# Will this change to a Trainium2 kernel pass its check?

The kernel runs 4 model parts in a row (deberta, fastc, griffin, zamba) on the 8 cores of one Trainium2 chip. It is written with Tile and Bass and kept as a source tree under src/, which a build step joins into one file. The check builds it, runs it in the instruction-level simulator with the race detector on, and compares the outputs with a reference. The source before the change passes.

## The change

~~~diff
--- a/src/deberta/mix.py
+++ b/src/deberta/mix.py
@@ -49,7 +49,7 @@
     bias = lambda out, cols: pe.matmul(out, lhsT=g.c.pick[:, B_O, 0:ROWS], rhs=d.flat[:, cols], start=False, stop=cols is RIGHT)
     bias(outs[0], LEFT)
     wide(g, picked, spread_a, spread_d)
-    clock.keep(g, 6, 16)
+    clock.keep(g, 6, 22)
     pe.wait_ge(spread_a, 3)
     pe.wait_ge(spread_d, 3)
     for out, cols in zip(outs, (LEFT, RIGHT)):
--- a/src/fastc/attend.py
+++ b/src/fastc/attend.py
@@ -1,6 +1,6 @@
 from src.common import clock, softmax, stream
 from src.common.window import OWN, ROWS
-from src.fastc.config import D, E, HEADS, KC, STREAM
+from src.fastc.config import D, E, HEADS, KC, STREAM, piece_of
 from src.fastc.plan import FLAT, W_MID
 def run(g):
     f, arena = g.fastc, g.arena
@@ -10,20 +10,20 @@
     scaled = g.sem.pool[0]
     w = stream.slot(g, W_MID)
     done = {
-        (scored, HEADS): [f.qz[:], f.kts[:], g.c.ones[:]],
+        (scored, HEADS): [f.qz[:], *(t[:] for t in f.kts), g.c.ones[:]],
         (raised, HEADS): arena.held(0, 2),
         (moved, HEADS): [*arena.held(4)],
         (kept, HEADS): [*arena.held(5)],
         (scaled, HEADS - 1): [f.stat[:], g.c.eye2[:]],
         (turned, 2 * HEADS): [f.p[:], f.diag[:]],
-        (mixed, HEADS): [f.vs[:], f.pt[:]],
+        (mixed, HEADS): [*(t[:] for t in f.vs), f.pt[:]],
         (stored, 1): arena.held(6),
         (summed, 1): [f.mixt[:], f.flat[:], g.c.pick[:], w[:], *arena.held(STREAM)],
         (peaked, HEADS): [],
         (inverted, HEADS + 1): [f.stat[:], g.c.eye2[:]],
     }
     with g.tc.tile_critical(name="fc_attend", done=done):
-        clock.keep(g, 6, 22)
+        clock.keep(g, 6, 4)
         score(g, 0, scored, raised)
         for s in range(HEADS + 3):
             if s + 1 < HEADS:
@@ -47,11 +47,10 @@
     pe, f = g.nc.tensor, g.fastc
     if h >= 2:
         pe.wait_ge(raised, h - 1)
+    i, at = piece_of(h // 2)
     for j in range(2):
-        keys = f.kts[:, j * 4 : j * 4 + 4, h // 2 * OWN : (h // 2 + 1) * OWN]
+        keys = f.kts[i][:, j * 4 : j * 4 + 4, at * OWN : (at + 1) * OWN]
         last = pe.matmul(g.arena.pair(h % 2, 384)[0:ROWS, j, :], lhsT=f.qz[:, h, :], rhs=keys, start=True, stop=True)
-        if h == j == 0:
-            stream.arrived(g, last)
     last.then_inc(scored, 1)
 def keep(g, h, turned, mixed, kept, moved):
     f = g.fastc
@@ -66,8 +65,12 @@
     pe.wait_ge(moved, h + 1)
     pe.wait_ge(kept, h + 1)
     out = g.arena.bank(6)[h % 2 * E : h % 2 * E + E, h // 2 * ROWS : (h // 2 + 1) * ROWS]
+    i, at = piece_of(h // 2)
     for r in range(8):
-        last = pe.matmul(out, lhsT=f.vs[:, r, h * E : (h + 1) * E], rhs=f.pt[:, h % 2, r, :], start=r == 0, stop=r == 7)
+        values = f.vs[i][:, r, at * 2 * E + h % 2 * E : at * 2 * E + h % 2 * E + E]
+        last = pe.matmul(out, lhsT=values, rhs=f.pt[:, h % 2, r, :], start=r == 0, stop=r == 7)
+        if r == 0 and h == 4:
+            stream.arrived(g, last)
     last.then_inc(mixed, 1)
 def project(g, mixed, stored, summed):
     nc, f, w = g.nc, g.fastc, stream.slot(g, W_MID)
--- a/src/fastc/config.py
+++ b/src/fastc/config.py
@@ -1,9 +1,12 @@
 T, D, HEADS, E, F = 768, 512, 8, 64, 2048
 KC, FC = D // 128, F // 128
 TAPS, REACH = 9, 4
+PIECES = ((0, 1), (1, 1), (2, 2))
 EPS = 1e-5
 EPS2 = 4 * EPS
 STREAM = 7
+def piece_of(chunk):
+    return next((i, chunk - first) for i, (first, count) in enumerate(PIECES) if chunk < first + count)
 def spec(every, pair):
     return {}
 
--- a/src/fastc/load.py
+++ b/src/fastc/load.py
@@ -39,6 +39,6 @@
                 nc.vector.tensor_scalar(f.taps[:, j, k, :], g.c.eye[:], f.cols[:, at : at + 1], None, vectors.MULT).then_inc(tapped, 1)
 def clear(g):
     f = g.fastc
-    for t in (f.qz[:], f.u[:, :, 0:REACH], f.u[:, :, REACH + ROWS :], f.vs[OWN:P, :, :], f.pt[OWN:P, :, :, :]):
+    for t in (f.qz[:], f.u[:, :, 0:REACH], f.u[:, :, REACH + ROWS :], *(v[OWN:P, :, :] for v in f.vs), f.pt[OWN:P, :, :, :]):
         g.nc.gpsimd.memset(t, 0.0)
 
--- a/src/fastc/plan.py
+++ b/src/fastc/plan.py
@@ -27,10 +27,16 @@
     "qk": (5408, [ROWS, 2, D], BF16),
     "by": (7456, [ROWS, 2, D], F32),
     "qz": (41696, [P, HEADS, ROWS], BF16),
-    "own": (13056, [P, KC, OWN], BF16),
+    "own0": (13056, [P, OWN], BF16),
+    "own1": (13248, [P, OWN], BF16),
+    "own2": (13440, [P, 2 * OWN], BF16),
     "v": (13824, [ROWS, D], BF16),
-    "kts": (14848, [P, 8, KC * OWN], BF16),
-    "vs": (43424, [P, 8, D], BF16),
+    "kts0": (14848, [P, 8, OWN], BF16),
+    "kts1": (16384, [P, 8, OWN], BF16),
+    "kts2": (17920, [P, 8, 2 * OWN], BF16),
+    "vs0": (43424, [P, 8, P], BF16),
+    "vs1": (45472, [P, 8, P], BF16),
+    "vs2": (47520, [P, 8, 2 * P], BF16),
     "p": (29184, [ROWS, 3, T], BF16),
     "diag": (33792, [ROWS, 2, ROWS], BF16),
     "pt": (51616, [P, 2, 8, ROWS], BF16),
@@ -42,6 +48,8 @@
     "t": (7456, [ROWS, D], F32),
     "y": (56000, [ROWS, D], BF16),
 }
+def pieces(f):
+    f.own, f.kts, f.vs = [f.own0, f.own1, f.own2], [f.kts0, f.kts1, f.kts2], [f.vs0, f.vs1, f.vs2]
 def loads(ins):
     w = lambda n: ins["fastc_w_" + n]
     out = {}
--- a/src/fastc/project.py
+++ b/src/fastc/project.py
@@ -1,94 +1,90 @@
 from concourse import mybir
-from src.common import spread, stream
+from src.common import clock, spread, stream
 from src.common.arena import BF16
 from src.common.window import MINE, ROWS
-from src.fastc.config import D, EPS2, KC, STREAM
-from src.fastc.half import fed, norm, norm_done
+from src.fastc.config import D, EPS2, KC, PIECES, STREAM
+from src.fastc.half import HALVES, fed, norm, norm_done
 from src.fastc.plan import FLAT, W_PW2, W_QKV, WIDE
 ALU = mybir.AluOpType
 Q, K, V = range(3)
-def keys(g):
+def run(g):
     nc, f, arena = g.nc, g.fastc, g.arena
-    made, turned = g.sem.pe[:2]
-    filed = g.sem.act[0]
-    spun = g.sem.dve[0]
+    made, turned, picked = g.sem.pe[:3]
+    filed, spread_a = g.sem.act[:2]
+    spun, doubled = g.sem.dve[:2]
     total = arena.bank(STREAM)[0:ROWS, :]
-    w = stream.slot(g, W_QKV)
+    w, w_pw2 = stream.slot(g, W_QKV), stream.slot(g, W_PW2)
     done = norm_done(g, f.ht) | {
-        (made, 2): [f.ht[:], w[:], f.flat[:], g.c.pick[:], *arena.held(STREAM)],
-        (spun, 4): [f.by[:], f.turn[:], *arena.held(0)],
-        (turned, 1): [f.qk[:]],
-        (filed, 2): [f.own[:], f.v[:], *arena.held(0, 6)],
+        (made, 3): [f.ht[:], w[:], f.flat[:], g.c.pick[:], *arena.held(STREAM)],
+        (spun, 16): [f.by[:], f.turn[:], *arena.held(0, 2)],
+        (turned, 4): [f.qk[:], g.c.eye[:]],
+        (filed, 1): [f.own0[:]],
+        (filed, 2): [f.own1[:]],
+        (filed, 3): [f.own2[:], *arena.held(5, 6)],
+        (filed, 4): [f.v[:]],
+        (filed, 8): [f.qz[:], *arena.held(0, 1, 3)],
+        (doubled, 1): [w_pw2[:]],
+        (picked, 2): [g.deberta.flat[:]],
+        (spread_a, 2): [f.wide[:], *arena.held(4, 6)],
     }
-    with g.tc.tile_critical(name="fc_keys", done=done):
+    done = {key: held for key, held in done.items() if key != (g.sem.norm.flipped, 2)} | {(g.sem.norm.flipped, 2): [f.cen[:], g.c.ones[:]]}
+    with g.tc.tile_critical(name="fc_project", done=done):
         norm(g, 0, total, None, EPS2, "g_a", "b_a", f.ht)
         make(g, K, 0, made, fed(g))
+        make(g, Q, 2, made, None)
+        for n, bank in ((K, 0), (Q, 2)):
+            for half in range(2):
+                spin(g, n, half, bank, (made, 1 + (n == Q)), spun)
+        outs = [turn(g, K, half, (6, 5)[half], (spun, 4 * half + 4), turned) for half in range(2)]
+        for i, (first, count) in enumerate(PIECES):
+            half = first * 2 // KC
+            nc.scalar.wait_ge(turned, 1 + half)
+            src = outs[half][:, first % 2 : first % 2 + count, MINE]
+            nc.scalar.copy(f.own[i][:].rearrange("p (k t) -> p k t", k=count), src).then_inc(filed, 1)
         make(g, V, 1, made, None)
-        spin(g, K, 0, (made, 1), spun)
-        nc.scalar.wait_ge(made, 2)
+        nc.scalar.wait_ge(made, 3)
         nc.scalar.copy(f.v[:], arena.bank(1)[0:ROWS, :]).then_inc(filed, 1)
-        out = turn(g, K, 6, (spun, 4), turned)
-        nc.scalar.wait_ge(turned, 1)
-        nc.scalar.copy(f.own[:], out[:, :, MINE]).then_inc(filed, 1)
-def queries(g):
-    nc, f, arena = g.nc, g.fastc, g.arena
-    made, turned = g.sem.pe[:2]
-    filed = g.sem.act[0]
-    spun, doubled = g.sem.dve[:2]
-    picked, spread_a = g.sem.pe[2], g.sem.act[1]
-    w, w_pw2 = stream.slot(g, W_QKV), stream.slot(g, W_PW2)
-    done = {
-        (doubled, 1): [w_pw2[:]],
-        (made, 1): [f.ht[:], w[:], f.flat[:], g.c.pick[:]],
-        (spun, 4): [f.by[:], f.turn[:], *arena.held(2)],
-        (turned, 1): [f.qk[:], g.c.eye[:]],
-        (filed, 2): [f.qz[:], *arena.held(5)],
-        (picked, 2): [g.deberta.flat[:]],
-        (spread_a, 2): [f.wide[:], *arena.held(0, 4)],
-    }
-    with g.tc.tile_critical(name="fc_queries", done=done):
-        make(g, Q, 2, made, None)
-        spin(g, Q, 2, (made, 1), spun)
-        out = turn(g, Q, 5, (spun, 4), turned)
-        nc.scalar.wait_ge(turned, 1)
-        for i in range(2):
-            lanes = slice(i * 64, i * 64 + 64)
-            nc.scalar.copy(f.qz[lanes, i::2, :], out[lanes]).then_inc(filed, 1)
-        pieces = [(i, slice(0, D), bank, 0) for i, bank in zip(WIDE.values(), (0, 4))]
-        outs = [("act", arena.bank(bank)[0:ROWS, :], f.wide[0:ROWS, i, :], i + 1) for i, bank in enumerate((0, 4))]
+        for half in range(2):
+            out = turn(g, Q, half, (3, 0)[half], (spun, 4 * half + 12), turned)
+            nc.scalar.wait_ge(turned, 3 + half)
+            for i in range(2):
+                lanes = slice(i * 64, i * 64 + 64)
+                nc.scalar.copy(f.qz[lanes, 4 * half + i : 4 * half + 4 : 2, :], out[lanes, :, :]).then_inc(filed, 1)
+        nc.vector.tensor_scalar(w_pw2[:, 0 : KC * D], w_pw2[:, 0 : KC * D], 2.0, None, ALU.mult).then_inc(doubled, 1)
+        pieces = [(i, slice(0, D), bank, 0) for i, bank in zip(WIDE.values(), (4, 6))]
+        outs = [("act", arena.bank(bank)[0:ROWS, :], f.wide[0:ROWS, i, :], i + 1) for i, bank in enumerate((4, 6))]
+        nc.tensor.wait_ge(filed, 3)
         spread.rows(g, g.deberta.flat, pieces, outs, picked, spread_a, None)
-        nc.vector.tensor_scalar(w_pw2[:, 0 : KC * D], w_pw2[:, 0 : KC * D], 2.0, None, ALU.mult).then_inc(doubled, 1)
+        clock.keep(g, 5, 8)
 def make(g, n, bank, made, waits):
     pe, f, w = g.nc.tensor, g.fastc, stream.slot(g, W_QKV)
     out = g.arena.bank(bank)[0:ROWS, :]
-    bias = lambda: pe.matmul(out, lhsT=g.c.pick[:, FLAT["b_" + "qkv"[n]], 0:ROWS], rhs=f.flat[:], start=n != Q, stop=n == Q)
-    if n != Q:
-        bias()
+    pe.matmul(out, lhsT=g.c.pick[:, FLAT["b_" + "qkv"[n]], 0:ROWS], rhs=f.flat[:], start=True, stop=False)
     for k in range(KC):
         if waits:
             pe.wait_ge(*waits[k])
-        last = pe.matmul(out, lhsT=f.ht[:, k, :], rhs=w[:, (n * KC + k) * D : (n * KC + k + 1) * D], start=n == Q and k == 0, stop=n != Q and k == KC - 1)
-    if n == Q:
-        stream.free(g, W_QKV, last)
-        last = bias()
+        last = pe.matmul(out, lhsT=f.ht[:, k, :], rhs=w[:, (n * KC + k) * D : (n * KC + k + 1) * D], start=False, stop=k == KC - 1)
+        if n == V and k == 0:
+            stream.free(g, W_QKV, last)
     last.then_inc(made, 1)
-def spin(g, n, bank, ready, spun):
-    dve, f = g.nc.vector, g.fastc
-    both = g.arena.bank(bank)[0:ROWS, :].rearrange("t (h e) -> t h e", e=32)
+def spin(g, n, half, bank, ready, spun):
+    dve, f, cols = g.nc.vector, g.fastc, HALVES[half]
+    both = g.arena.bank(bank)[0:ROWS, cols].rearrange("t (h e) -> t h e", e=32)
     dve.wait_ge(*ready)
     for i in range(2):
-        by = f.turn[:, 2 * (n == Q) + i, :].unsqueeze(1).to_broadcast([ROWS, 16, 32])
-        dve.tensor_tensor(f.by[:, i, :].rearrange("t (h e) -> t h e", e=32), both, by, ALU.mult).then_inc(spun, 1)
-    c, s, out = (t.rearrange("t (h s e) -> t h s e", s=2, e=32) for t in (f.by[:, 0, :], f.by[:, 1, :], f.qk[:, n, :]))
-    dve.wait_ge(spun, 2)
+        by = f.turn[:, 2 * (n == Q) + i, :].unsqueeze(1).to_broadcast([ROWS, 8, 32])
+        dve.tensor_tensor(f.by[:, i, cols].rearrange("t (h e) -> t h e", e=32), both, by, ALU.mult).then_inc(spun, 1)
+    c, s, out = (t.rearrange("t (h s e) -> t h s e", s=2, e=32) for t in (f.by[:, 0, cols], f.by[:, 1, cols], f.qk[:, n, cols]))
+    dve.wait_ge(spun, 8 * (n == Q) + 4 * half + 2)
     dve.tensor_tensor(out[:, :, 0, :], c[:, :, 0, :], s[:, :, 1, :], ALU.subtract).then_inc(spun, 1)
     dve.tensor_tensor(out[:, :, 1, :], c[:, :, 1, :], s[:, :, 0, :], ALU.add).then_inc(spun, 1)
-def turn(g, n, bank, ready, turned):
+def turn(g, n, half, bank, ready, turned):
     pe, f = g.nc.tensor, g.fastc
-    out = g.arena.bank(bank, BF16)[:, 0 : KC * ROWS].rearrange("p (k t) -> p k t", k=KC)
+    out = g.arena.bank(bank, BF16)[:, 0 : KC // 2 * ROWS].rearrange("p (k t) -> p k t", k=KC // 2)
     pe.wait_ge(*ready)
-    for k in range(KC):
-        last = pe.transpose(out[:, k, :], f.qk[:, n, k * 128 : (k + 1) * 128], g.c.eye[0:ROWS, 0:ROWS])
+    for i in range(KC // 2):
+        k = KC // 2 * half + i
+        last = pe.transpose(out[:, i, :], f.qk[:, n, k * 128 : (k + 1) * 128], g.c.eye[0:ROWS, 0:ROWS])
     last.then_inc(turned, 1)
     return out
 
--- a/src/fastc/sends.py
+++ b/src/fastc/sends.py
@@ -1,9 +1,13 @@
 from src.common.window import MINE, OWN
+from src.fastc.config import PIECES
 def keys_outs(g):
-    return [g.fastc.kts[:], g.fastc.vs[0:OWN, :, :]]
+    return [*(t[:] for t in g.fastc.kts), *(t[0:OWN, :, :] for t in g.fastc.vs)]
 def keys(g, x):
-    x.gather(0, g.fastc.own[:].rearrange("p k t -> p (k t)"), "R p f -> S p R f")
-    x.gather(1, g.fastc.v[MINE, :], "R p f -> S p R f")
+    f = g.fastc
+    for kind, i in (("k", 0), ("k", 1), ("v", 0), ("k", 2), ("v", 1), ("v", 2)):
+        first, count = PIECES[i]
+        src = f.own[i][:] if kind == "k" else f.v[MINE, first * 128 : (first + count) * 128]
+        x.gather(i + 3 * (kind == "v"), src, "R p f -> S p R f")
 def rows_outs(g):
     return [g.y_all[1][:, :, :]]
 def rows(g, x, i):
--- a/src/schedule.py
+++ b/src/schedule.py
@@ -18,6 +18,7 @@
     lay = lambda name, consts, at, plan: g.arena.lay(name, shift(consts, at) | shift(plan, work), WORK)
     g.deberta = lay("de", de_plan.CONSTS, 0, de_plan.WORK)
     g.fastc = lay("fc", fc_plan.CONSTS, fc_at, fc_plan.WORK)
+    fc_plan.pieces(g.fastc)
     g.griffin = lay("gr", gr_plan.CONSTS, gr_at, gr_plan.WORK)
     g.zamba = lay("za", za_plan.CONSTS, 0, za_plan.WORK)
     dram = lambda name, shape: g.nc.dram_tensor(name, shape, BF16)
@@ -59,15 +60,15 @@
     tables.fetch(g, ACT.Exp)
     fc_load.late(g)
     za_load.run(g)
-    with Exchange(g.tc, fc_sends.keys_outs(g) + de_sends.rows_outs(g)) as x:
-        fc_project.keys(g)
+    with Exchange(g.tc, fc_sends.keys_outs(g)) as x:
+        fc_project.run(g)
         fc_sends.keys(g, x)
-        de_sends.rows(g, x, 2)
-    fc_project.queries(g)
     fc_attend.run(g)
     stream.feed(g, 15, 22, 2)
     tables.fetch(g, ACT.Sigmoid)
     fc_conv.run(g)
+    with Exchange(g.tc, de_sends.rows_outs(g)) as x:
+        de_sends.rows(g, x, 0)
     stream.feed(g, 23, 24)
     fc_half.run(g, 2)
     stream.feed(g, 25, 27)
~~~

## Review

The diff reorders the fastc projection, splits the gathered keys and values into three pieces each, and moves the deberta rows exchange. In what order do the sections and exchanges run around the projection?

~~~text
$ cat -n src/schedule.py | sed -n '1,80p'
1	from concourse import mybir
2	from src.common import stream, tables
3	from src.common.arena import BF16, WORK
4	from src.common.consts import Consts
5	from src.common.exchange import Exchange
6	from src.common.window import OWN
7	from src.deberta import attend as de_attend, ffn as de_ffn, load as de_load, mix as de_mix, plan as de_plan, project as de_project, sends as de_sends
8	from src.fastc import attend as fc_attend, close as fc_close, conv as fc_conv, half as fc_half, load as fc_load, plan as fc_plan, project as fc_project, sends as fc_sends
9	from src.griffin import enter as gr_enter, load as gr_load, mlp as gr_mlp, plan as gr_plan, recur as gr_recur, rows as gr_rows, sends as gr_sends
10	from src.zamba import close as za_close, enter as za_enter, load as za_load, mix as za_mix, plan as za_plan, sends as za_sends
11	ACT = mybir.ActivationFunctionType
12	def place(g):
13	    g.loads = de_plan.loads(g.ins) | fc_plan.loads(g.ins) | gr_plan.loads(g.ins)
14	    shift = lambda plan, by: {n: (at + by, *rest) for n, (at, *rest) in plan.items()}
15	    fc_at = max(de_plan.END, za_plan.END)
16	    gr_at = fc_at + fc_plan.END
17	    work = gr_at + gr_plan.END
18	    lay = lambda name, consts, at, plan: g.arena.lay(name, shift(consts, at) | shift(plan, work), WORK)
19	    g.deberta = lay("de", de_plan.CONSTS, 0, de_plan.WORK)
20	    g.fastc = lay("fc", fc_plan.CONSTS, fc_at, fc_plan.WORK)
21	    g.griffin = lay("gr", gr_plan.CONSTS, gr_at, gr_plan.WORK)
22	    g.zamba = lay("za", za_plan.CONSTS, 0, za_plan.WORK)
23	    dram = lambda name, shape: g.nc.dram_tensor(name, shape, BF16)
24	    g.y_all = [dram("y0_all", [8, OWN, 768]), dram("y1_all", [8, OWN, 512]), dram("y2_all", [512, 8, 128])]
25	def run(g):
26	    place(g)
27	    g.c = Consts(g.nc, g.arena)
28	    g.c.index()
29	    de_load.first(g)
30	    g.c.made()
31	    g.loads |= za_plan.loads(g.ins, g.c.pid)
32	    de_load.slots(g)
33	    de_load.run(g)
34	    deberta(g)
35	    fastc(g)
36	    griffin(g)
37	    zamba(g)
38	def deberta(g):
39	    de_project.run(g)
40	    g.c.turned()
41	    fc_load.run(g)
42	    with Exchange(g.tc, de_sends.heads_outs(g)) as x:
43	        de_attend.run(g)
44	        de_sends.heads(g, x)
45	    stream.sent(g, 1.0)
46	    g.c.picks()
47	    fc_load.clear(g)
48	    gr_load.clear(g)
49	    tables.fetch(g, ACT.Gelu_apprx_tanh)
50	    de_mix.run(g)
51	    stream.feed(g, 5, 11)
52	    fc_load.prepare(g)
53	    de_ffn.run(g)
54	    stream.feed(g, 12, 14)
55	    gr_load.run(g)
56	    tables.fetch(g, ACT.Silu)
57	def fastc(g):
58	    fc_half.run(g, 1)
59	    tables.fetch(g, ACT.Exp)
60	    fc_load.late(g)
61	    za_load.run(g)
62	    with Exchange(g.tc, fc_sends.keys_outs(g) + de_sends.rows_outs(g)) as x:
63	        fc_project.keys(g)
64	        fc_sends.keys(g, x)
65	        de_sends.rows(g, x, 2)
66	    fc_project.queries(g)
67	    fc_attend.run(g)
68	    stream.feed(g, 15, 22, 2)
69	    tables.fetch(g, ACT.Sigmoid)
70	    fc_conv.run(g)
71	    stream.feed(g, 23, 24)
72	    fc_half.run(g, 2)
73	    stream.feed(g, 25, 27)
74	def griffin(g):
75	    gr_load.prepare(g)
76	    tables.fetch(g, ACT.Gelu_apprx_tanh)
77	    with Exchange(g.tc, gr_sends.u_outs(g) + fc_sends.rows_outs(g)) as x:
78	        fc_close.run(g)
79	        gr_enter.scale(g)
80	        gr_enter.run(g)
~~~

Where does src/fastc/plan.py place each tile, and which stream pieces does fastc load?

~~~text
$ cat -n src/fastc/plan.py | sed -n '1,55p'
1	from src.common.arena import BF16, F32, P
2	from src.common.stream import cols, rows
3	from src.common.window import OWN, ROWS
4	from src.fastc.config import D, FC, HEADS, KC, REACH, T, TAPS
5	COLS = {n: KC * i for i, n in enumerate(("g_f1", "b_f1", "g_a", "b_a", "g_c", "b_c", "g_dw", "b_dw", "g_f2", "b_f2"))}
6	TAP = 10 * KC
7	COLS |= {"b_f1up": TAP + TAPS * KC, "b_f2up": TAP + TAPS * KC + FC, "b_pw1": TAP + TAPS * KC + 2 * FC}
8	NCOLS = COLS["b_pw1"] + 2 * KC
9	FLAT = {n: i for i, n in enumerate(("b_f1down", "b_q", "b_k", "b_v", "b_f2down", "b_o", "b_pw2"))}
10	WIDE = {"g_out": 2, "b_out": 3}
11	F1_UP, F1_DOWN, W_QKV, W_MID, W_PW2, F2_UP, F2_DOWN = 8, 10, 12, 13, 14, 15, 17
12	CONSTS = {
13	    "rows": (0, [P, P], BF16),
14	    "cols": (256, [P, NCOLS], F32),
15	    "flat": (736, [P, D], BF16),
16	    "wide": (1760, [P, 2, D], BF16),
17	    "turn": (3808, [ROWS, 4, 32], BF16),
18	    "taps": (4096, [P, TAPS, KC, P], BF16),
19	}
20	END = 13312
21	WORK = {
22	    "cen": (0, [ROWS, D], BF16),
23	    "ht": (1024, [P, KC, ROWS], BF16),
24	    "hid": (1888, [P, FC, ROWS], BF16),
25	    "bn": (5344, [ROWS, 1, 6], F32),
26	    "mv": (5376, [ROWS, 4], F32),
27	    "qk": (5408, [ROWS, 2, D], BF16),
28	    "by": (7456, [ROWS, 2, D], F32),
29	    "qz": (41696, [P, HEADS, ROWS], BF16),
30	    "own": (13056, [P, KC, OWN], BF16),
31	    "v": (13824, [ROWS, D], BF16),
32	    "kts": (14848, [P, 8, KC * OWN], BF16),
33	    "vs": (43424, [P, 8, D], BF16),
34	    "p": (29184, [ROWS, 3, T], BF16),
35	    "diag": (33792, [ROWS, 2, ROWS], BF16),
36	    "pt": (51616, [P, 2, 8, ROWS], BF16),
37	    "stat": (37536, [ROWS, HEADS, 4], F32),
38	    "mixt": (37664, [P, KC, ROWS], BF16),
39	    "gate": (38528, [P, KC, ROWS], F32),
40	    "u": (55072, [P, KC, ROWS + 2 * REACH], BF16),
41	    "u2": (11552, [P, KC, ROWS], BF16),
42	    "t": (7456, [ROWS, D], F32),
43	    "y": (56000, [ROWS, D], BF16),
44	}
45	def loads(ins):
46	    w = lambda n: ins["fastc_w_" + n]
47	    out = {}
48	    for n, up, down in ((1, F1_UP, F1_DOWN), (2, F2_UP, F2_DOWN)):
49	        for i in range(2):
50	            out[up + i] = [(0, cols(w(f"f{n}up"), 1024 * i, 1024))]
51	            out[down + i] = [(0, rows(w(f"f{n}down"), 8 * i, 8 * i + 8))]
52	    out[W_QKV] = [(n * KC * D, rows(w(c), 0, KC)) for n, c in enumerate("qkv")]
53	    out[W_MID] = [(0, rows(w("pw1"), 0, KC)), (KC * 2 * D, rows(w("o"), 0, KC))]
54	    out[W_PW2] = [(0, rows(w("pw2"), 0, KC))]
55	    return out
~~~

The schedule imports Exchange from src/common/exchange.py. What do its lines hold?

~~~text
$ grep -rnE . src/common/exchange.py
1:GROUP = [list(range(8))]
2:class Exchange:
3:    def __init__(self, tc, outs):
4:        self.outs, self.context = outs, tc.collective(replica_groups=GROUP, shared_outs=list(outs), sems=len(outs))
5:    def __enter__(self):
6:        self.cc = self.context.__enter__()
7:        return self
8:    def __exit__(self, *error):
9:        return self.context.__exit__(*error)
10:    def scatter(self, i, src, pattern, view=None):
11:        self._send(i, src, view, rearrange=pattern)
12:    def gather(self, i, src, pattern, view=None):
13:        self._send(i, src, view, repeat=pattern)
14:    def _send(self, i, src, view, **pattern):
15:        out = self.outs[i] if view is None else view
16:        inc = self.cc.remote_dma_broadcast_einops(out, src, remote_sem=self.cc.sems[i], **pattern)
17:        self.cc.wait_inc(self.cc.sems[i], inc, acquire=[self.outs[i]])
~~~

How do free, arrived, feed and slot in src/common/stream.py count?

~~~text
$ cat -n src/common/stream.py | sed -n '1,59p'
1	from types import SimpleNamespace
2	from src.common.arena import BF16, P, WEIGHTS, recut
3	UNIT = 2048
4	TURNS = 8
5	PLACES = (
6	    (0, 2, ()), (2, 3, ()), (5, 3, ()), (8, 3, ()), (11, 3, ()), (14, 3, ()),
7	    (17, 3, ()), (20, 3, ()), (23, 2, ()), (25, 2, ()), (0, 2, (0,)), (2, 2, (1,)),
8	    (4, 3, (1, 2)), (7, 3, (2, 3)), (10, 1, (3,)), (11, 2, (4,)), (13, 2, (4, 5)), (15, 2, (5,)),
9	    (17, 2, (6,)), (19, 3, (6, 7)), (22, 3, (7, 8)), (0, 3, (10, 11)), (3, 3, (11, 12)), (6, 2, (12, 13)),
10	    (8, 3, (13, 14)), (11, 3, (15, 16)), (14, 3, (16, 17)), (17, 2, (18,)), (19, 2, (19,)), (21, 2, (19, 20)),
11	    (23, 4, (9, 20)), (0, 4, (21, 22)), (4, 2, (22,)), (6, 2, (23,)),
12	)
13	def ring(nc, tc, arena):
14	    put = lambda n, first, units: arena.put(f"load{n}", [P, units * UNIT], BF16, WEIGHTS[0] + first * UNIT * 2)
15	    return SimpleNamespace(
16	        slots=[put(n, first, units) for n, (first, units, _) in enumerate(PLACES)],
17	        landed=[tc.alloc_semaphore(f"landed{i}") for i in range(TURNS)],
18	        freed=[tc.alloc_semaphore(f"freed{i}") for i in range(TURNS)],
19	        calm=tc.alloc_semaphore("calm"),
20	    )
21	def slot(g, n):
22	    return g.ring.slots[n]
23	def feed(g, first, last, calm=0):
24	    for n in range(first, last + 1):
25	        load(g, n, g.loads[n], calm)
26	def free(g, n, reader):
27	    reader.then_inc(g.ring.freed[n % TURNS], 1)
28	def sent(g, us):
29	    sp, issued = g.nc.sync, g.sem.pool[3]
30	    with g.tc.tile_critical(name="sent", done={(issued, 1): []}):
31	        g.nc.gpsimd.nop().then_inc(issued, 1)
32	        sp.wait_ge(issued, 1)
33	        sp.nop(cycle_cnt=int(us * 1200))
34	def arrived(g, first):
35	    first.then_inc(g.ring.calm, 1)
36	def load(g, n, pieces, calm):
37	    sp, tensor = g.nc.sync, slot(g, n)
38	    landed = g.ring.landed[n % TURNS]
39	    with g.tc.tile_critical(name=f"load{n}", done={(landed, 16 * len(pieces)): [tensor[:]]}):
40	        if calm:
41	            sp.wait_ge(g.ring.calm, calm)
42	        for m in PLACES[n][2]:
43	            sp.wait_ge(g.ring.freed[m % TURNS], m // TURNS + 1)
44	        for first, view, *rest in pieces:
45	            lane, step = rest or (0, view.shape[-1])
46	            out = tensor[lane : lane + view.shape[0], first : first + 1]
47	            runs = [[step, view.shape[1]]] if len(view.shape) == 3 else []
48	            sp.dma_start(out=recut(out, [out.ap[0], *runs, [1, view.shape[-1]]]), in_=view).then_inc(landed, 16)
49	def rows(w, lo, hi):
50	    return w[lo * P : hi * P, :].rearrange("(k p) n -> p k n", p=P)
51	def cols(w, at, n):
52	    return w[:, at : at + n].rearrange("(k p) n -> p k n", p=P)
53	def rows_inner(w):
54	    return w[:, :].rearrange("(p k) n -> p k n", p=P)
55	def bring(g, name, sem, queue, items):
56	    done = {(sem, 16 * len(items)): list({out.tensor.name: g.arena.whole(out) for out, _ in items}.values())}
57	    with g.tc.tile_critical(name=name, done=done):
58	        for out, view in items:
59	            queue.dma_start(out=out, in_=view).then_inc(sem, 16)
~~~

Sizes of own, kts and vs pieces add up to the old ends if OWN is 96. Hazards named: the source of the deberta rows overwritten before its later send; the early free of W_QKV; calm and the later arrival; banks 0, 3, 4, 5, 6; the merged counts; collective semaphores. What do the deberta sends hold?

~~~text
$ grep -rnE . src/deberta/sends.py
1:from src.common.arena import recut
2:from src.common.window import MINE, OWN, ROWS
3:from src.deberta.config import D
4:def heads_outs(g):
5:    return [g.deberta.mixr[:]]
6:def heads(g, x):
7:    mixt = g.deberta.mixt[:, 0:ROWS]
8:    x.scatter(0, recut(mixt, [mixt.ap[0], [OWN, 8], [1, ROWS]]), "R p S a -> S p R a")
9:def rows_outs(g):
10:    return [g.y_all[0][:, :, 0:D]]
11:def rows(g, x, i):
12:    x.gather(i, g.deberta.y[MINE, :], "R p f -> S R p f")
~~~

The earlier lines did not show the deberta layout. Where do the deberta work tiles lie against the fastc tiles?

~~~text
$ cat -n src/deberta/plan.py | sed -n '1,55p'
1	from src.common.arena import BF16, F32, P
2	from src.common.stream import cols, rows
3	from src.common.window import LEFT, RIGHT, ROWS
4	from src.deberta.config import D, E, FC, KC, T
5	B_O, B_DOWN = 0, 1
6	WIDE = {"g_a": 2, "b_a": 3, "g_m": 4, "b_m": 5}
7	B_Q, B_K, B_V, G_A, B_A, B_UP = 0, 1, 2, 3, 9, 15
8	COLS = 39
9	W_QKV, W_O, W_UP, W_DOWN = 0, 1, 2, 5
10	CONSTS = {
11	    "rows": (0, [40, P], BF16),
12	    "cols": (256, [P, 40], F32),
13	    "far_a": (416, [P, 1408], BF16),
14	    "far_b": (3232, [P, 1024], BF16),
15	    "flat": (5280, [P, D], BF16),
16	    "wide": (6816, [P, 4, D], BF16),
17	    "xr": (12960, [ROWS, D], BF16),
18	}
19	END = 14496
20	WORK = {
21	    "x0": (0, [P, 2, D], BF16),
22	    "x1": (3072, [P, 2, D], BF16),
23	    "x2": (6144, [P, 2, D], BF16),
24	    "pt": (0, [P, 2, 6, 384], BF16),
25	    "xt": (9216, [P, KC, T], BF16),
26	    "hid": (9216, [P, FC, ROWS], BF16),
27	    "hi": (14400, [ROWS, D], BF16),
28	    "lo": (15936, [ROWS, D], BF16),
29	    "w": (18432, [P, 3, KC, P], BF16),
30	    "res": (18432, [ROWS, D], F32),
31	    "qt": (23040, [P, T], BF16),
32	    "qb": (24576, [P, 384], BF16),
33	    "cen": (23040, [ROWS, D], BF16),
34	    "ka": (25344, [P, T], BF16),
35	    "x1t": (25344, [P, KC, ROWS], BF16),
36	    "v": (26880, [P, 6, P], BF16),
37	    "y": (26880, [ROWS, D], BF16),
38	    "p": (37088, [P, 3, T], BF16),
39	    "diag": (31488, [P, 2, P], BF16),
40	    "stat": (32000, [P, 9, 4], F32),
41	    "mixt": (32160, [P, LEFT + T + RIGHT], BF16),
42	    "mixr": (33728, [P, 8, ROWS], BF16),
43	    "bn": (35456, [ROWS, 2, 6], F32),
44	    "mv": (35520, [ROWS, 4], F32),
45	    "kb": (35552, [P, T], BF16),
46	}
47	def loads(ins):
48	    w = lambda n: ins["deberta_w_" + n]
49	    out = {}
50	    heads = w("o")[:, :].rearrange("(i h e) n -> e i h n", i=4, h=3)
51	    out[W_O] = [(j * D, heads[:, :, h, :], lane, 2 * D) for j in range(2) for h, lane in ((2 * j, 0), (1, E))]
52	    for i in range(3):
53	        out[W_UP + i] = [(0, cols(w("up"), 1024 * i, 1024))]
54	        out[W_DOWN + i] = [(0, rows(w("down"), 8 * i, 8 * i + 8))]
55	    return out
~~~

The diff builds one merged done table with several counts for one semaphore, and the collective of the Tile context is unseen. Where do the pages speak of the collective's shared_outs, acquire and sems, or of done?

~~~text
$ grep -rnE 'collective\(|wait_inc|done=|shared_outs' docs
(library or docs, not printed)
~~~

The spread waits on filed 3 before banks 4 and 6.

~~~text
$ cat -n docs/trainium-docs/programming-models/02-tile.md | sed -n '116,172p'
(library or docs, not printed)
~~~

deberta.y lies at 26880 to 28416, and its send moves from before attention to after the convolution. Which griffin work tiles lie on those bytes?

~~~text
$ cat -n src/griffin/plan.py | sed -n '1,78p'
1	from src.common.arena import BF16, F32, P
2	from src.common.stream import rows
3	from src.common.window import OWN as OWN_ROWS, ROWS
4	from src.griffin.config import CHUNKS, CUT, D, IN, KD, KF, KI, MAIN, OWN, SIDE_BY_SIDE, T, TAPS
5	B_R, B_I, RATE, TAIL_COLS, RATE0 = 0, 1, 2, 3, 6
6	G_A, G_M = 7, 15
7	NCOLS = 23
8	W_U, W_Y, W_GATE, W_O, W_MLP, W_DOWN = 19, 21, 23, 24, 26, 27
9	CONSTS = {
10	    "rows": (0, [P, P], BF16),
11	    "cols": (256, [P, NCOLS], F32),
12	    "half": (352, [P, 2], F32),
13	    "decay": (384, [P, 3], F32),
14	    "by_chunk": (416, [P, 2 + TAPS, CHUNKS], BF16),
15	    "bias": (544, [P, 2, CHUNKS], F32),
16	    "flat": (640, [P, SIDE_BY_SIDE + D], BF16),
17	}
18	END = 2912
19	WORK = {
20	    "hs": (0, [ROWS, IN], BF16),
21	    "ss": (1792, [ROWS, 4], F32),
22	    "x": (1856, [OWN, IN], BF16),
23	    "mixr": (2880, [P, CUT, OWN], BF16),
24	    "tail_mixr": (3776, [P, CHUNKS - CUT, OWN], BF16),
25	    "sq2": (4160, [OWN, 2, IN], F32),
26	    "xh": (8256, [OWN, 2, D], BF16),
27	    "hst": (8256, [P, 2, KI, ROWS], BF16),
28	    "u": (9984, [P, CHUNKS, ROWS], BF16),
29	    "uc0": (12160, [P, 4, OWN_ROWS], BF16),
30	    "uc1": (12928, [P, 6, OWN_ROWS], BF16),
31	    "u_block": (4160, [P, CUT, OWN_ROWS], BF16),
32	    "u_tail": (5504, [P, CHUNKS - CUT, OWN_ROWS], BF16),
33	    "side_block": (6080, [P, CUT, OWN_ROWS], BF16),
34	    "side_tail": (7424, [P, CHUNKS - CUT, OWN_ROWS], BF16),
35	    "ht": (12352, [P, KD, OWN], BF16),
36	    "xt": (13376, [P, KD, OWN], BF16),
37	    "act": (14848, [P, 2, 256], BF16),
38	    "hid0": (15872, [P, KF, 256], BF16),
39	    "hid1": (17408, [P, KF, 256], BF16),
40	    "us0": (15872, [P, 8, 4 * OWN_ROWS], BF16),
41	    "us1": (22016, [P, 8, 6 * OWN_ROWS], BF16),
42	    "hs2": (20992, [P, 8, KD * OWN], BF16),
43	    "u_own": (31232, [SIDE_BY_SIDE, 8, OWN_ROWS], BF16),
44	    "tail_u": (32768, [SIDE_BY_SIDE, 8, OWN_ROWS], BF16),
45	    "side_own": (34304, [SIDE_BY_SIDE, 8, OWN_ROWS], BF16),
46	    "tail_side": (35840, [SIDE_BY_SIDE, 8, OWN_ROWS], BF16),
47	    "mix": (37440, [P, T], BF16),
48	    "tail_mix": (38464, [SIDE_BY_SIDE, T], BF16),
49	    "th": (39488, [SIDE_BY_SIDE, T], F32),
50	    "xts": (41632, [P, 8, OWN], BF16),
51	    "taps": (43296, [P, CHUNKS, TAPS, P], BF16),
52	    "w_gate": (57024, [P, 2, CHUNKS, MAIN], BF16),
53	    "w_gate_tail": (61504, [P, CHUNKS, SIDE_BY_SIDE], BF16),
54	    "keep": (43296, [P, 2, T], F32),
55	    "gate": (47392, [P, 2, T], F32),
56	    "feed": (51488, [P, 2, T], F32),
57	    "part0": (43296, [P, KD, 256], BF16),
58	    "part1": (47392, [P, KD, 256], BF16),
59	    "parts0": (51488, [P, 8, 256], BF16),
60	    "parts1": (55584, [P, 8, 256], BF16),
61	    "yt0": (59680, [P, 256], BF16),
62	    "yt1": (60192, [P, 256], BF16),
63	    "y0": (42656, [P, 2, P], BF16),
64	    "y1": (27648, [P, 2, P], BF16),
65	}
66	def loads(ins):
67	    w = lambda n: ins["griffin_w_" + n]
68	    out = {}
69	    for first, n in ((W_U, "u"), (W_Y, "y")):
70	        for h in range(2):
71	            out[first + h] = [(0, rows(w(n), 4 * h, 4 * h + 4))]
72	    runs = lambda n: w(n)[:, :].rearrange("(p k) n -> p (k n)", k=CHUNKS)
73	    out[W_GATE] = [(i * CHUNKS * 160, runs(n)) for i, n in enumerate("ri")]
74	    for h in range(2):
75	        out[W_O + h] = [(0, runs("o")[:, 5 * h * D : 5 * (h + 1) * D])]
76	    out[W_MLP] = [(i * 8 * 384, rows(w("m" + n), 0, 8)) for i, n in enumerate(("gate", "up"))]
77	    out[W_DOWN] = [(0, rows(w("mdown"), 0, KF))]
78	    return out
~~~

For sections with done=, 02-tile.md says that Tile raises each wait_ge of the body on a listed semaphore by what that semaphore had counted when the section began. griffin us1 (22016, 8 x 576 x 2 = 9216 bytes, to 31232) covers deberta.y. The page names lib/concourse/tile.py. How does that file guard a send's source?

~~~text
$ grep -rnE 'class TileCollectiveContext|source|local_sem|REBASE|at most|def (remote|wait_inc|_send|__enter__|__exit__)' lib/concourse/tile.py
(library or docs, not printed)
~~~

The text on local_sem starts at line 632. What does it say of a send without one, since src/common/exchange.py gives no local_sem?

~~~text
$ cat -n lib/concourse/tile.py | sed -n '603,682p'
(library or docs, not printed)
~~~

A send without local_sem takes one of Tile's few DMA-complete semaphores, and each send on that semaphore waits for the previous one first; us1's overlay of deberta.y is likely ordered. The weights of the early free are Q, K and V units 4, 5 and 6 of load 12; load 22 takes units 3 to 5, load 23 takes 6 and 7 after freed of 13. When does src/fastc/conv.py free W_MID?

~~~text
$ cat -n src/fastc/conv.py | sed -n '1,80p'
1	from concourse import mybir
2	from src.common import clock, norms, stream
3	from src.common.arena import recut
4	from src.common.consts import EDGE
5	from src.common.window import LEFT, ROWS
6	from src.fastc.config import D, EPS, EPS2, KC, REACH, STREAM, TAPS
7	from src.fastc.half import HALVES, fed, norm, norm_done
8	from src.fastc.plan import COLS, FLAT, W_MID, W_PW2
9	ACT, ALU = mybir.ActivationFunctionType, mybir.AluOpType
10	def run(g):
11	    nc, f, arena, s = g.nc, g.fastc, g.arena, g.sem.norm
12	    widened, swept, summed = g.sem.pe[:3]
13	    opened = g.sem.act[0]
14	    gated = g.sem.dve[0]
15	    total, swept_rows = arena.bank(STREAM)[0:ROWS, :], arena.bank(2)[0:ROWS, :]
16	    w_mid, w_pw2 = stream.slot(g, W_MID), stream.slot(g, W_PW2)
17	    done = norm_done(g, f.ht) | {
18	        (widened, 2): [f.ht[:], w_mid[:]],
19	        (opened, KC): [],
20	        (gated, KC + 1): [f.gate[:], f.cols[:], g.c.table[:], *arena.held(0)],
21	        (swept, 1): [f.u[:], f.taps[:]],
22	        (s.tallied, 6): [f.bn[:]],
23	        (s.rooted, 2): [g.c.root[:]],
24	        (s.centred_d, 4): [f.mv[:], *arena.held(2)],
25	        (s.flipped, 4): [f.cen[:], g.c.eye[:], g.c.ones[:], *arena.held(6)],
26	        (s.fed_a, 2 + KC): [f.u2[:], f.ht[:], *arena.held(4, 5)],
27	        (summed, 1): [f.u2[:], f.flat[:], g.c.pick[:], w_pw2[:], *arena.held(STREAM)],
28	    }
29	    done = {key: held for key, held in done.items() if key not in ((s.tallied, 3), (s.rooted, 1), (s.centred_d, 2), (s.flipped, 2), (s.fed_a, 2))}
30	    with g.tc.tile_critical(name="fc_conv", done=done):
31	        norm(g, 0, total, None, EPS2, "g_c", "b_c", f.ht)
32	        widen(g, widened)
33	        gate(g, widened, opened, gated)
34	        clock.keep(g, 6, 4)
35	        nc.tensor.wait_ge(gated, KC + 1)
36	        for k in range(KC):
37	            for j in range(TAPS):
38	                out = swept_rows[:, k * 128 : (k + 1) * 128]
39	                last = nc.tensor.matmul(out, lhsT=f.u[:, k, j : j + ROWS], rhs=f.taps[:, j, k, :], start=j == 0, stop=j == TAPS - 1)
40	                if j == k == 0:
41	                    stream.free(g, W_MID, last)
42	        last.then_inc(swept, 1)
43	        norms.moments(g, 1, [(swept_rows, (swept, 1))], f.bn, f.mv, EPS)
44	        norms.centre(g, 1, [("dve", swept_rows[:, half], f.cen[:, half]) for half in HALVES], f.mv)
45	        clock.keep(g, 6, 7)
46	        parts = (((0, 1), 4, (s.centred_d, 3), "act"), ((2, 3), 5, (s.centred_d, 4), "act"))
47	        norms.flip(g, 1, f.cen[:], parts, f.u2, f.cols[:, COLS["g_dw"] : COLS["g_dw"] + KC], f.cols[:, COLS["b_dw"] : COLS["b_dw"] + KC], ACT.Silu)
48	        for k in range(KC):
49	            nc.tensor.wait_ge(s.fed_a, 2 + k + 1)
50	            last = nc.tensor.matmul(total, lhsT=f.u2[:, k, :], rhs=w_pw2[:, k * D : (k + 1) * D], start=False, stop=False, skip_group_check=True)
51	        stream.free(g, W_PW2, last)
52	        nc.tensor.matmul(total, lhsT=g.c.pick[:, FLAT["b_pw2"], 0:ROWS], rhs=f.flat[:], start=False, stop=True, skip_group_check=True).then_inc(summed, 1)
53	def widen(g, widened):
54	    pe, f, w = g.nc.tensor, g.fastc, stream.slot(g, W_MID)
55	    for half in (1, 0):
56	        bank = g.arena.bank(half)[:, 0 : KC * ROWS].rearrange("p (b t) -> p b t", b=KC)
57	        for b in range(KC):
58	            at = (half * KC + b) * 128
59	            for k in range(KC):
60	                if half and b == 0:
61	                    pe.wait_ge(*fed(g)[k])
62	                last = pe.matmul(bank[:, b, :], lhsT=w[:, k * 2 * D + at : k * 2 * D + at + 128], rhs=f.ht[:, k, :], start=k == 0, stop=k == KC - 1)
63	        last.then_inc(widened, 1)
64	def gate(g, widened, opened, gated):
65	    act, dve, f = g.nc.scalar, g.nc.vector, g.fastc
66	    bank = lambda half: g.arena.bank(half)[:, 0 : KC * ROWS].rearrange("p (b t) -> p b t", b=KC)
67	    bias = lambda half, b: f.cols[:, COLS["b_pw1"] + half * KC + b : COLS["b_pw1"] + half * KC + b + 1]
68	    act.wait_ge(widened, 1)
69	    for b in range(KC):
70	        act.activation(f.gate[:, b, :], bank(1)[:, b, :], ACT.Sigmoid, bias=bias(1, b)).then_inc(opened, 1)
71	    dve.wait_ge(widened, 2)
72	    for b in range(KC):
73	        dve.wait_ge(opened, b + 1)
74	        dve.scalar_tensor_tensor(f.u[:, b, REACH : REACH + ROWS], bank(0)[:, b, :], bias(0, b), f.gate[:, b, :], ALU.add, ALU.mult).then_inc(gated, 1)
75	    ends = f.u[:, :, REACH : REACH + LEFT]
76	    ends = recut(ends, [ends.ap[0], ends.ap[1], [ROWS - LEFT, 2], [1, LEFT]])
77	    real = g.c.table[:, EDGE : EDGE + LEFT]
78	    real = recut(real, [real.ap[0], [0, KC], [ROWS - LEFT, 2], [1, LEFT]])
79	    dve.wait_ge(gated, KC)
80	    dve.tensor_tensor(ends, ends, real, ALU.mult).then_inc(gated, 1)
~~~

conv.py frees W_MID on PE at line 41, after the whole projection. Unread: the griffin and zamba loaders, and the lowest limits of the send instruction. Does the check agree with a pass?

## Verdict

1. Layout: own, kts and vs split at 13056/13248/13440, 14848/16384/17920 and 43424/45472/47520. If OWN is 96 they end at 13824, 20992 and 51616, the old ends.
2. Early free of W_QKV at V, k 0: load 12 has Q, K, V in units 4, 5, 6. Load 22 takes units 3 to 5, read by earlier PE matmuls; load 23 takes unit 6 and waits for W_MID's free (conv.py 41), later on PE. The done key (made, 3) lists w too.
3. Banks: K turns use 6 and 5; PE waits filed 3 before writing 4, 6 and 5 again. Q turns use 3 and 0 after spun 12 and 16. The done key (spread_a, 2) lists banks 4 and 6.
4. Counts: made 3, spun 16, turned 4, filed 8 match the increments; the waits on spun and turned name their half. All four are listed in done=, so Tile adds the entry count to the body's waits on them.
5. calm: PE raises it at head 4; attention needs no load behind 15 on SP.
6. deberta.y (26880 to 28416) is untouched by fastc's plan until the later send. Griffin us1 covers it; the later send and us1's writes are likely ordered.
7. Heaviest risk: items 2 and 6; item 2 comes out ordered, item 6 likely so. Griffin and zamba loaders were not read and stay open; gr_load.run and za_load.run keep their place before both versions of the send, and gr_load.prepare comes after both; likely harmless.

Forecast: passes.

## The check

~~~text
tile_stack_deberta_fastc_griffin_zamba.py: 48 modules, 2486 lines
Relative error of output 0 in the simulator: 3.128e-03
Relative error of output 1 in the simulator: 4.646e-03
Relative error of output 2 in the simulator: 7.251e-03
Relative error of output 3 in the simulator: 8.437e-03
1 passed
~~~

## What the pass rests on

The check passed with four outputs within 8.437e-03. The wait of PE on filed 3 in src/fastc/project.py is the one line that orders the ACT copies of own0, own1 and own2 before PE reuses banks 6 and 5. Does the race detector report its removal?

The wait nc.tensor.wait_ge(filed, 3) orders the ACT copies that read the K turns in banks 6 and 5 before PE writes the spread of b_out into bank 6 and clock.keep writes bank 5. The other PE waits of that stretch name spun, which DVE raises without having waited for these ACT copies. Without the wait nothing orders ACT's reads of banks 6 and 5 with PE's writes, so the run should end in a data race.

~~~diff
--- a/src/fastc/project.py
+++ b/src/fastc/project.py
@@ -53,7 +53,6 @@
         nc.vector.tensor_scalar(w_pw2[:, 0 : KC * D], w_pw2[:, 0 : KC * D], 2.0, None, ALU.mult).then_inc(doubled, 1)
         pieces = [(i, slice(0, D), bank, 0) for i, bank in zip(WIDE.values(), (4, 6))]
         outs = [("act", arena.bank(bank)[0:ROWS, :], f.wide[0:ROWS, i, :], i + 1) for i, bank in enumerate((4, 6))]
-        nc.tensor.wait_ge(filed, 3)
         spread.rows(g, g.deberta.flat, pieces, outs, picked, spread_a, None)
         clock.keep(g, 5, 8)
 def make(g, n, bank, made, waits):
~~~

Data race: the race detector should report RaceCondition on PSUM bank 6 (or bank 5), between an ACT copy into own0, own1 or own2 and a PE matmul of spread.rows or clock.keep.

~~~text
tile_stack_deberta_fastc_griffin_zamba.py: 48 modules, 2485 lines
E   concourse.bass_interp.WorkerRaceCondition: Worker process crashed during simulation: 1 (exit code 1), 2 (exit code 1), 3 (exit code 1), 4 (exit code 1), 5 (exit code 1), 6 (exit code 1), 7 (exit code 1), 8 (exit code 1)
E   Worker 1 raised bass_rust.PsumBankConflict: PSUM bank conflict (core 0): PE WRITE(bank6) and the earlier Activation READ(bank6) both use PSUM bank 6, partitions 0-31, and nothing orders them: the earlier instruction is Activation instruction #89 and engine PE is only synchronized with Activation instructions through #87. Two engines may not access one 2048-byte PSUM bank within the same 32-partition quadrant at the same time, reads included and whether or not their bytes overlap (here partitions 0-127 on Activation and 0-107 on PE): the bank is one single-ported RAM per partition and the hardware does not arbitrate. On trn2 the NEFF runs to completion and NRT reports TRAINIUM_NC_ERROR_TYPE_PSUM_COLLISION (NRT_EXEC_COMPLETED_WITH_ERR, code 1004), a colliding read can return corrupted data and a colliding Activation or DVE write is mostly dropped; measured for every pairing of a PE write, an Activation read or write and a DVE read or write in one block, clean across quadrants and across banks. Order the two with a semaphore wait, or put them on different banks. (neuron-cc's schedul
E   Prior Instruction I-1761 : ACT TensorCopy wait:S[pe1]>=24 out=[dt.bfloat16@timed_kernel/fc_own1_177_set:[[96, 128], [1, 96]]] in=[dt.bfloat16@bank6_set+116:[[1024, 128], [1, 96]]]  update:S[act0]++1 layer=timed_kernel
E   Current Instruction I-1785 :  PE Matmult out=[dt.float32@bank6_set:[[512, 108], [1, 512]]] in=[dt.bfloat16@timed_kernel/de_flat_134_set:[[768, 128], [1, 512]], dt.bfloat16@timed_kernel/pick_303_set+384:[[896, 128], [1, 108]]] start_tensor_calc=True stop_tensor_calc=True tile_size=(128, 128) tile_position=(0, 0)  update:S[pe2]++1 layer=timed_kernel
E   Prior READ AP: PhysicalAccessPattern(ap=[[1024, 128], [1, 96]], offset=116, dtype=dt.bfloat16, dynamic_ap_info=None, memref='bank6', memsetref='bank6_set', shape_register=None, bass_ap=None)
E   Current WRITE AP: PhysicalAccessPattern(ap=[[512, 108], [1, 512]], offset=0, dtype=dt.float32, dynamic_ap_info=None, memref='bank6', memsetref='bank6_set', shape_register=None, bass_ap=None)
E   Prior Instruction Traceback:
E     File "test_sim_stack_deberta_fastc_griffin_zamba.py", line 1161, in test_tile_stack_deberta_fastc_griffin_zamba
E       _rtest()
E     File "test_sim_stack_deberta_fastc_griffin_zamba.py", line 867, in test_tile_stack_deberta_fastc_griffin_zamba
E       _ret = tile_stack_deberta_fastc_griffin_zamba_kernel(tc, ins, outs)
E     File "src/main.py:26, in tile_stack_deberta_fastc_griffin_zamba_kernel
E       schedule__run(g)
E     File "src/schedule.py:36, in schedule__run
E       schedule__fastc(g)
E     File "src/schedule.py:64, in schedule__fastc
E       fastc_project__run(g)
E     File "src/fastc/project.py:43, in fastc_project__run
E       nc.scalar.copy(f.own[i][:].rearrange("p (k t) -> p k t", k=count), src).then_inc(filed, 1)
E   Current Instruction Traceback:
E     File "test_sim_stack_deberta_fastc_griffin_zamba.py", line 1161, in test_tile_stack_deberta_fastc_griffin_zamba
E       _rtest()
E     File "test_sim_stack_deberta_fastc_griffin_zamba.py", line 867, in test_tile_stack_deberta_fastc_griffin_zamba
E       _ret = tile_stack_deberta_fastc_griffin_zamba_kernel(tc, ins, outs)
E     File "src/main.py:26, in tile_stack_deberta_fastc_griffin_zamba_kernel
E       schedule__run(g)
E     File "src/schedule.py:36, in schedule__run
E       schedule__fastc(g)
E     File "src/schedule.py:64, in schedule__fastc
E       fastc_project__run(g)
E     File "src/fastc/project.py:56, in fastc_project__run
E       common_spread__rows(g, g.deberta.flat, pieces, outs, picked, spread_a, None)
E     File "src/common/spread.py:6, in common_spread__rows
E       nc.tensor.matmul(out, lhsT=g.c.pick[:, lane, 0:common_window__ROWS], rhs=table[:, cols], start=True, stop=True).then_inc(picked, 1)
E   (The other workers' errors are in this exception's `raised`, and on stderr.)
1 failed
~~~

## Why

In src/fastc/project.py the K turns lie in banks 6 and 5, and ACT copies them into own0, own1 and own2, raising filed to 3. PE waits for filed 3 before spread.rows writes banks 4 and 6 and clock.keep writes bank 5. The changed kernel passed; with that wait alone removed, worker 1 raised PsumBankConflict on bank 6, between the ACT copy into own1 and the matmul at src/common/spread.py line 6. The forecast for that run had named RaceCondition instead. The runs do not isolate bank 5, the early free of W_QKV or the later send of deberta.y.

In these versions, the spread of the fastc projection held on banks 0 and 4, which no turn used, and on banks 4 and 6 behind the wait for filed 3; it failed on bank 6 without that wait.

Read before the verdict: src/schedule.py:1-80, src/fastc/plan.py:1-55, src/common/stream.py:1-59, src/deberta/plan.py:1-55, docs/trainium-docs/programming-models/02-tile.md:116-172, src/griffin/plan.py:1-78, lib/concourse/tile.py:603-682, src/fastc/conv.py:1-80.
